# Will this change to a Trainium2 kernel pass its check?

The kernel runs 3 model parts in a row (sana, mpt1b, qwenmoe) on the 8 cores of one Trainium2 chip. It is written with Tile and Bass and kept as a source tree under src/, which a build step joins into one file. The check builds it, runs it in the instruction-level simulator with the race detector on, and compares the outputs with a reference. The source before the change passes.

## The change

~~~diff
--- a/src/common/arena.py
+++ b/src/common/arena.py
@@ -27,8 +27,8 @@
         for other, a, b, f, l in self.placed:
             assert hi <= a or b <= lo or last < f or l < first, f"{name} and {other} share bytes"
         self.placed.append((name, lo, hi, first, last))
-        self.made.append((self.nc.alloc_sbuf_tensor_at(name, list(shape), dtype, offset=self.base + lo), first, last))
-        return self.made[-1][0]
+        self.made.append(self.nc.alloc_sbuf_tensor_at(name, list(shape), dtype, offset=self.base + lo))
+        return self.made[-1]
 class Shelf:
     def __init__(self, arena, region, offset=0):
         self.arena, self.region, self.offset = arena, region, offset
--- a/src/common/banks.py
+++ b/src/common/banks.py
@@ -4,7 +4,6 @@
     def __init__(self, nc, es, i):
         self.t = es.enter_context(nc.psum_tensor(f"bank{i}", [128, 512], F32))
         self.free = ()
-        self.used = False
     @property
     def f32(self):
         return self.t[:]
@@ -18,6 +17,5 @@
         bank = self.banks[self.i % len(self.banks)]
         self.i += 1
         wait(pe, *bank.free)
-        bank.used = True
         return bank
 
--- a/src/common/env.py
+++ b/src/common/env.py
@@ -15,9 +15,6 @@
         self.wide = Ring(banks[4:8])
         self.stream = Stream(tc)
         self.exchange = Exchange(tc)
-    def begin(self):
-        for bank in self.banks:
-            bank.used = False
-    def tensors(self, first, last):
-        return [t[:] for t, a, b in self.arena.made if a <= last and b >= first] + [b.t[:] for b in self.banks if b.used]
+    def memory(self, names):
+        return [t[:] for t in (*self.arena.made, *(b.t for b in self.banks)) if t.name in names]
 
--- a/src/common/outputs.py
+++ b/src/common/outputs.py
@@ -27,7 +27,7 @@
         wait(self.e.nc.gpsimd, self.arrive.at(), self.sent.at())
 class Spread:
     def __init__(self, e, name):
-        self.e = e
+        self.e, self.buffers = e, []
         self.sent, self.arrive = Tick(e.tc, f"{name}_sent"), Tick(e.tc, f"{name}_here", fresh=True)
     def send(self, dst, src, ready):
         g = self.e.nc.gpsimd
@@ -35,6 +35,9 @@
         op = g.remote_dma_broadcast_einops(dst, src, remote_sem=self.arrive.sem, local_sem=self.sent.sem, repeat="R p n -> S p R n")
         self.arrive.n += op.ins.remote_sem_inc()
         self.sent.n += g.remote_dma_broadcast_local_sem_inc
+        self.buffers.append(dst)
     def finish(self):
-        wait(self.e.nc.gpsimd, self.arrive.at(), self.sent.at())
+        g = self.e.nc.gpsimd
+        wait(g, self.arrive.at(), self.sent.at())
+        g.clobber_nop([g.lower_ap(b) for b in self.buffers])
 
--- a/src/mpt1b/order.py
+++ b/src/mpt1b/order.py
@@ -6,8 +6,7 @@
     for i in range(8, 16, 2):
         prepare.load_up(e, m, k.ins, i, i + 2, [e.pe.at()])
     prepare.load_out(e, m, k.ins, [])
-    for i in range(8):
-        prepare.load_down(e, m, k.ins, i, k.free_sana)
+    down = lambda i: prepare.load_down(e, m, k.ins, i, [*k.free_sana, e.pe.at()])
     QK, T, S, X, here, M, C, x2 = {}, {}, {}, {}, {}, {}, {}, {}
     def scored(t):
         T[t] = qkv.turned(e, c, m, t, QK[t])
@@ -25,28 +24,34 @@
         C[t] = columns.centred(e, m, 3 + t, m.x2[:, t, :], y)
     send = lambda t: x2.__setitem__(t, columns.send(e, c, m, 3 + t, m.x2T[t], C[t]))
     residual(0)
+    down(0)
     mixed(2)
+    down(1)
     residual(1, lambda: send(0))
+    down(2)
     k.gw_up = prepare.fold(e, m, "up", [Gm])
     send(1)
     k.y0.finish()
     return x2, residual, send
 def mlp_tiles(k, x2, residual, send):
     e, c, m, q, gw = k.e, k.c, k.m, k.q, k.gw_up
+    for i in range(3, 8):
+        prepare.load_down(e, m, k.ins, i, [])
+    k.H = []
+    def hidden(t, *calls):
+        e.nc.scalar.preload_act_table_set(k.ROOTS)
+        k.H.append(mlp.hidden(e, c, m, t, x2[t], gw, columns.merged(e, c, m, 3 + t, x2[t]), calls))
+    hidden(0, lambda: residual(2))
     qprep.load_query(e, q, k.ins, [])
-    k.M = [columns.merged(e, c, m, 3, x2[0])]
-    k.H = [mlp.hidden(e, c, m, 0, x2[0], gw, k.M[0], [lambda: residual(2)])]
+    send(2)
+    hidden(1)
     for i in range(4):
         qprep.load_keys(e, q, k.ins, i, [])
+    part = mlp.parts(e, m, 0, mlp.turned(e, c, m, 0, k.H[0]))
     qprep.load_weights(e, q, k.ins, [e.pe.at()])
-    send(2)
-    e.nc.scalar.preload_act_table_set(k.ROOTS)
-    k.M += [columns.merged(e, c, m, 3 + t, x2[t]) for t in (1, 2)]
-    k.H.append(mlp.hidden(e, c, m, 1, x2[1], gw, k.M[1]))
-    qprep.load_values(e, q, k.ins, [e.pe.at()])
+    hidden(2)
+    qprep.load_values(e, q, k.ins, [])
     qprep.load_out(e, q, k.ins, [])
-    part = mlp.parts(e, m, 0, mlp.turned(e, c, m, 0, k.H[0]))
-    k.H.append(mlp.hidden(e, c, m, 2, x2[2], gw, k.M[2]))
     k.read = [e.pe.at()]
     return last(k, 0, part)
 def last(k, t, here):
--- a/src/schedule.py
+++ b/src/schedule.py
@@ -40,10 +40,12 @@
     def first(self):
         self.x2 = mpt1b.attention(self, sana.tail(self, *sana.attention(self)))
     def second(self):
+        y = mpt1b.mlp_tiles(self, *self.x2)
+        self.tokens = tokens.handed_over(self.e, self.c, self.q, self.m.y1, y)
+    def third(self):
         e, c, m, q = self.e, self.c, self.m, self.q
-        x = tokens.handed_over(e, c, q, m.y1, mpt1b.mlp_tiles(self, *self.x2))
         e.nc.scalar.preload_act_table_set(self.ROOTS)
-        s, h = qwenmoe.Steps(self, x), mmlp.turned(e, c, m, 1, self.H[1])
+        s, h = qwenmoe.Steps(self, self.tokens), mmlp.turned(e, c, m, 1, self.H[1])
         here = mmlp.parts(e, m, 1, h, [[], [s.keys], [s.keys], [s.project]])
         h = mmlp.turned(e, c, m, 2, self.H[2])
         self.part = mmlp.parts(e, m, 2, h, [[s.query, s.score], [s.soften], [s.weigh], [s.mix]])
@@ -51,7 +53,7 @@
         self.y2.send(q.y2_all[:], q.y2[:], [qattend.output(e, c, q, s.here)])
         self.y1[0].finish()
         self.y2.finish()
-    def third(self):
+    def fourth(self):
         mpt1b.last(self, 2, self.part)
         self.y1[1].finish()
         self.e.exchange.finish()
@@ -60,31 +62,34 @@
         for engine in (nc.tensor, nc.scalar, nc.vector, nc.gpsimd, nc.sync):
             engine.drain().then_inc(sem, 1)
         return 5
+def store_y0(tc, k, out):
+    y0, q = out[:, :].rearrange("(t p) d -> p t d", p=128), tc.nc.sync
+    with tc.If(q.partition_id() == 0):
+        for r in range(8):
+            part = k.y0.buf[r - 1, :, :].rearrange("p (t n) -> p t n", t=4) if r else k.p.y0[:]
+            q.dma_start(out=y0[:, :, 256 * r:256 * r + 256], in_=part[:, :, 0:256])
+            q.dma_start(out=y0[:, :, 2048 + 24 * r:2072 + 24 * r], in_=part[:, :, 256:280])
+def section(tc, k, name, body):
+    done, end = {}, tc.alloc_semaphore(f"end_{name}")
+    with tc.tile_critical(name=name, done=done):
+        block = tc.nc.cur_bb.bb
+        first = len(block.instructions)
+        body()
+        operands = [getattr(a, "bass_ap", None) for i in block.instructions[first:] for a in (*i.ins, *i.outs)]
+        done[end, k.end(end)] = k.e.memory({a.tensor.name for a in operands if a is not None})
 def run(tc, ins, outs):
-    nc = tc.nc
+    q = tc.nc.sync
     with ExitStack() as es:
         k = Stack(tc, es, ins)
         with tc.tile_critical(name="first"):
             k.start()
             k.first()
-        y0 = outs[0][:, :].rearrange("(t p) d -> p t d", p=128)
-        with tc.If(nc.sync.partition_id() == 0):
-            for r in range(8):
-                part = k.y0.buf[r - 1, :, :].rearrange("p (t n) -> p t n", t=4) if r else k.p.y0[:]
-                nc.sync.dma_start(out=y0[:, :, 256 * r:256 * r + 256], in_=part[:, :, 0:256])
-                nc.sync.dma_start(out=y0[:, :, 2048 + 24 * r:2072 + 24 * r], in_=part[:, :, 256:280])
-        y1 = lambda t: nc.sync.dma_start(out=outs[1][128 * t:128 * t + 128, :].rearrange("p (r n) -> p r n", r=8), in_=k.m.y1_all[t][:])
-        done, end = {}, tc.alloc_semaphore("end2")
-        with tc.tile_critical(name="second", done=done):
-            k.e.begin()
-            k.second()
-            done[end, k.end(end)] = k.e.tensors(4, 6)
+        section(tc, k, "second", k.second)
+        store_y0(tc, k, outs[0])
+        y1 = lambda t: q.dma_start(out=outs[1][128 * t:128 * t + 128, :].rearrange("p (r n) -> p r n", r=8), in_=k.m.y1_all[t][:])
+        section(tc, k, "third", k.third)
         y1(0), y1(1)
-        nc.sync.dma_start(out=outs[2][:, :].rearrange("p (r n) -> p r n", r=8), in_=k.q.y2_all[:])
-        done, end = {}, tc.alloc_semaphore("end3")
-        with tc.tile_critical(name="third", done=done):
-            k.e.begin()
-            k.third()
-            done[end, k.end(end)] = k.e.tensors(7, 7)
+        q.dma_start(out=outs[2][:, :].rearrange("p (r n) -> p r n", r=8), in_=k.q.y2_all[:])
+        section(tc, k, "fourth", k.fourth)
         y1(2)
 
~~~

## Review

The change itself splits the kernel into four critical sections and derives the operand lists of the last three from instructions. How does src/schedule.py build the sections and their end semaphores before the change?

~~~text
$ cat -n src/schedule.py | sed -n '1,80p'
1	from contextlib import ExitStack
2	from src.common.arena import Shelf
3	from src.common.consts import Consts
4	from src.common.env import Env
5	from src.common.gains import Gains
6	from src.common.outputs import Home, Spread
7	from src.mpt1b import mlp as mmlp, order as mpt1b, prepare as mprep
8	from src.mpt1b.plan import Plan as MptPlan
9	from src.qwenmoe import attend as qattend, order as qwenmoe, tokens
10	from src.qwenmoe.plan import Plan as QwenPlan
11	from src.sana import order as sana, prepare
12	from src.sana.loads import Slices
13	from src.sana.plan import Plan as SanaPlan
14	FIRST = ("sana_g_a", "sana_b_a")
15	MORE = ("sana_g_m", "sana_b_m", "mpt1b_g_a", "mpt1b_g_m", "qwenmoe_g_a")
16	class Stack:
17	    ROOTS = "natural_log_exp_and_others"
18	    def __init__(self, tc, es, ins):
19	        self.ins, self.e = ins, Env(tc, es)
20	        self.shelf = Shelf(self.e.arena, "S")
21	        self.y0, self.y2 = Home(self.e, "y0", [128, 4 * 280]), Spread(self.e, "y2")
22	        self.y1 = [Spread(self.e, f"y1_{i}") for i in range(2)]
23	    def start(self):
24	        e, ins = self.e, self.ins
25	        e.nc.scalar.preload_act_table_set(self.ROOTS)
26	        self.c = Consts(e, self.shelf)
27	        self.gains, self.more = (Gains(e, self.shelf, n, [(v, ins[v]) for v in vs], l) for n, vs, l in (("gains", FIRST, 0), ("more_gains", MORE, 6)))
28	        p = self.p = SanaPlan(e, self.shelf)
29	        self.m, self.q = MptPlan(e, self.shelf, p.mine), QwenPlan(e)
30	        self.q.ident16 = self.c.ident[0:16, 0:16]
31	        prepare.first_loads(e, p, ins, self.gains)
32	        self.more.load(e, p.more_rows, p.more_ends, "pool")
33	        prepare.late_loads(e, p, ins)
34	        here = Slices(e.nc, e.nc.gpsimd)
35	        mprep.small_loads(e, self.m, ins, here)
36	        prepare.small_loads(e, p, ins, here)
37	        mprep.load_attention(e, self.m, ins)
38	        prepare.clear(e, p)
39	        mprep.start(e, self.m)
40	    def first(self):
41	        self.x2 = mpt1b.attention(self, sana.tail(self, *sana.attention(self)))
42	    def second(self):
43	        e, c, m, q = self.e, self.c, self.m, self.q
44	        x = tokens.handed_over(e, c, q, m.y1, mpt1b.mlp_tiles(self, *self.x2))
45	        e.nc.scalar.preload_act_table_set(self.ROOTS)
46	        s, h = qwenmoe.Steps(self, x), mmlp.turned(e, c, m, 1, self.H[1])
47	        here = mmlp.parts(e, m, 1, h, [[], [s.keys], [s.keys], [s.project]])
48	        h = mmlp.turned(e, c, m, 2, self.H[2])
49	        self.part = mmlp.parts(e, m, 2, h, [[s.query, s.score], [s.soften], [s.weigh], [s.mix]])
50	        mpt1b.last(self, 1, here)
51	        self.y2.send(q.y2_all[:], q.y2[:], [qattend.output(e, c, q, s.here)])
52	        self.y1[0].finish()
53	        self.y2.finish()
54	    def third(self):
55	        mpt1b.last(self, 2, self.part)
56	        self.y1[1].finish()
57	        self.e.exchange.finish()
58	    def end(self, sem):
59	        nc = self.e.nc
60	        for engine in (nc.tensor, nc.scalar, nc.vector, nc.gpsimd, nc.sync):
61	            engine.drain().then_inc(sem, 1)
62	        return 5
63	def run(tc, ins, outs):
64	    nc = tc.nc
65	    with ExitStack() as es:
66	        k = Stack(tc, es, ins)
67	        with tc.tile_critical(name="first"):
68	            k.start()
69	            k.first()
70	        y0 = outs[0][:, :].rearrange("(t p) d -> p t d", p=128)
71	        with tc.If(nc.sync.partition_id() == 0):
72	            for r in range(8):
73	                part = k.y0.buf[r - 1, :, :].rearrange("p (t n) -> p t n", t=4) if r else k.p.y0[:]
74	                nc.sync.dma_start(out=y0[:, :, 256 * r:256 * r + 256], in_=part[:, :, 0:256])
75	                nc.sync.dma_start(out=y0[:, :, 2048 + 24 * r:2072 + 24 * r], in_=part[:, :, 256:280])
76	        y1 = lambda t: nc.sync.dma_start(out=outs[1][128 * t:128 * t + 128, :].rearrange("p (r n) -> p r n", r=8), in_=k.m.y1_all[t][:])
77	        done, end = {}, tc.alloc_semaphore("end2")
78	        with tc.tile_critical(name="second", done=done):
79	            k.e.begin()
80	            k.second()
~~~

The lines showed the first section without a done argument, the second with done and the semaphore end2, and y0 stores between them; the diff shows its list as tensors(4, 6). What does the whole of src/mpt1b/order.py hold, whose load order the change moves?

~~~text
$ cat -n src/mpt1b/order.py | sed -n '1,80p'
1	from src.mpt1b import attend, columns, mlp, prepare, qkv
2	from src.qwenmoe import prepare as qprep
3	def attention(k, x):
4	    e, c, m = k.e, k.c, k.m
5	    Gm = prepare.make_G(e, m, k.more, "mpt1b_g_m", [m.G_read])
6	    for i in range(8, 16, 2):
7	        prepare.load_up(e, m, k.ins, i, i + 2, [e.pe.at()])
8	    prepare.load_out(e, m, k.ins, [])
9	    for i in range(8):
10	        prepare.load_down(e, m, k.ins, i, k.free_sana)
11	    QK, T, S, X, here, M, C, x2 = {}, {}, {}, {}, {}, {}, {}, {}
12	    def scored(t):
13	        T[t] = qkv.turned(e, c, m, t, QK[t])
14	        S[t] = [attend.scores(e, m, t, h, [T[t], k.alibi]) for h in range(2)]
15	    def mixed(t):
16	        X[t] = [attend.turned(e, c, m, t, h, S[t][h]) for h in range(2)]
17	        here[t] = attend.mixed(e, c, m, t, X[t])
18	    for t in range(3):
19	        M[t] = columns.merged(e, c, m, t, x[t])
20	        QK[t] = qkv.queries_keys(e, c, m, t, x[t], k.gw_qkv, M[t], [lambda: scored(t - 1)] if t else [])
21	        qkv.values(e, m, t, M[t], [lambda: mixed(t - 1)] if t else [])
22	    scored(2)
23	    def residual(t, *calls):
24	        y = attend.residual(e, m, t, k.p.y0[:, t + 1, 0:256], here[t], calls)
25	        C[t] = columns.centred(e, m, 3 + t, m.x2[:, t, :], y)
26	    send = lambda t: x2.__setitem__(t, columns.send(e, c, m, 3 + t, m.x2T[t], C[t]))
27	    residual(0)
28	    mixed(2)
29	    residual(1, lambda: send(0))
30	    k.gw_up = prepare.fold(e, m, "up", [Gm])
31	    send(1)
32	    k.y0.finish()
33	    return x2, residual, send
34	def mlp_tiles(k, x2, residual, send):
35	    e, c, m, q, gw = k.e, k.c, k.m, k.q, k.gw_up
36	    qprep.load_query(e, q, k.ins, [])
37	    k.M = [columns.merged(e, c, m, 3, x2[0])]
38	    k.H = [mlp.hidden(e, c, m, 0, x2[0], gw, k.M[0], [lambda: residual(2)])]
39	    for i in range(4):
40	        qprep.load_keys(e, q, k.ins, i, [])
41	    qprep.load_weights(e, q, k.ins, [e.pe.at()])
42	    send(2)
43	    e.nc.scalar.preload_act_table_set(k.ROOTS)
44	    k.M += [columns.merged(e, c, m, 3 + t, x2[t]) for t in (1, 2)]
45	    k.H.append(mlp.hidden(e, c, m, 1, x2[1], gw, k.M[1]))
46	    qprep.load_values(e, q, k.ins, [e.pe.at()])
47	    qprep.load_out(e, q, k.ins, [])
48	    part = mlp.parts(e, m, 0, mlp.turned(e, c, m, 0, k.H[0]))
49	    k.H.append(mlp.hidden(e, c, m, 2, x2[2], gw, k.M[2]))
50	    k.read = [e.pe.at()]
51	    return last(k, 0, part)
52	def last(k, t, here):
53	    y = mlp.summed(k.e, k.c, k.m, t, here)
54	    k.y1[t // 2].send(k.m.y1_all[t][:], k.m.y1[:, t, :], [y])
55	    return y
~~~

Which regions and lifetimes does the plan of mpt1b give the down weights and y1 gathers?

~~~text
$ cat -n src/mpt1b/plan.py | sed -n '1,80p'
1	from src.common.arena import Shelf
2	from src.common.consts import BF, F32, P
3	from src.mpt1b.config import COLS, D, HIDDEN, HT, KT, T, TILES
4	LAST = (3, 3, 3, 4, 4, 5)
5	class Plan:
6	    def __init__(self, e, small, mine):
7	        a, self.mine = e.arena, mine
8	        self.w_qkv = a.place("mw_qkv", "M", 0, [P, KT, 3 * COLS], BF, 0, 3)
9	        self.w_o = a.place("mw_o", "M", 24576, [P, KT, COLS], BF, 0, 4)
10	        self.w_up = a.place("mw_up", "D", 20736, [P, KT, HIDDEN], BF, 1, 5)
11	        self.w_down = a.place("mw_down", "E", 0, [P, HT, D], BF, 3, 6)
12	        self.xT = [a.place(f"mxT{t}", "XT", 4608 * (5 + t), [P, KT, P], BF, 3, 3) for t in range(TILES)]
13	        self.x2T = [a.place(f"mx2T{t}", "XT", 4608 * (5 + t), [P, KT, P], BF, 4, 4 + t // 2) for t in range(TILES)]
14	        self.mixT = [a.place(f"mmixT{t}", "XT", 4608 * (1 + t), [P, KT, P], BF, 3, 3 + t // 2) for t in range(TILES)]
15	        self.got = [a.place(f"mgot{t}", "XT", 4608 * (1 + t), [P, 8, COLS], BF, 4 + t // 2, 5 + t) for t in range(TILES)]
16	        self.y1_all = [a.place(f"y1_all{t}", "XT", 4608 * i, [P, 8, COLS], BF, 5 + t, 6 + t // 2) for t, i in enumerate((5, 1, 7))]
17	        self.part = [a.place(f"mpart{i}", "XT", 4608 * 4 * i, [P, D], BF, 4, 6) for i in range(2)]
18	        s, end = Shelf(a, "D", 8192), Shelf(a, "D", 53504)
19	        self.qkN = [s.put(f"mqkN{i}", [P, 2 * COLS], BF, 3, 3) for i in range(2)]
20	        self.vN = s.put("mvN", [P, TILES, COLS], BF, 3, 3)
21	        self.qkT = s.put("mqkT", [P, 4, T], BF, 3, 3)
22	        self.s = [s.put(f"ms{h}", [P, T], F32, 3, 3) for h in range(2)]
23	        self.p = [s.put(f"mp{h}", [P, T], BF, 3, 3) for h in range(2)]
24	        self.bias = end.put("mbias", [P, 2, T], F32, 1, 3)
25	        self.pT = [x.put(f"mpT{h}", [P, T], BF, 3, 3) for h, x in enumerate((s, end))]
26	        self.gap, self.hide = (a.place(f"m{n}", "D", 8192 + at, [P, w], F32, 1, 1) for n, at, w in (("gap", 0, T), ("hide", 1536, P)))
27	        s = Shelf(a, "D", 8192)
28	        self.hid = [s.put(f"mhid{i}", [P, HIDDEN], BF, 4, 6) for i in range(2)]
29	        self.hidT = [s.put(f"mhidT{i}", [P, HT, P], BF, 4, 6) for i in range(2)]
30	        s = small
31	        self.x2 = s.put("mx2", [P, TILES, COLS], F32, 3, 7)
32	        self.y1 = s.put("my1", [P, TILES, COLS], BF, 5, 7)
33	        self.xc = [s.put(f"mxc{i}", [P, COLS], BF, 2, 3 + i) for i in range(2)]
34	        self.own = s.put("mown", [P, 2, COLS], BF, 0, 4)
35	        self.slope_bf = s.put("mslope_bf", [P, 2], BF, 0, 2)
36	        self.slope = s.put("mslope", [P, 4], F32, 0, 2)
37	        self.stat = [s.put(f"mstat{i}", [P, 8], F32, 2, 3 + i // 5) for i in range(2 * TILES)]
38	        self.stats = [s.put(f"mstats{i}", [P, 8, 8], F32, 2, LAST[i]) for i in range(2 * TILES)]
39	        self.tmp = [s.put(f"mtmp{i}", [P, 8], F32, 2, LAST[i]) for i in range(2 * TILES)]
40	        self.red = [s.put(f"mred{h}", [P, 8], F32, 3, 3) for h in range(2)]
41	        self.md = [s.put(f"mmd{i}", [P, P], BF, 0, 4 + i // 2) for i in range(TILES)]
42	        self.rows = [s.put(f"mrows{i}", [P, P], BF, 2, LAST[i]) for i in range(2 * TILES)]
43	        self.G = s.put("mG", [P, 17, 32], BF, 0, 3)
44	        s = Shelf(a, "W", 24576)
45	        self.gw_qkv = s.put("mgw_qkv", [P, 3 * COLS], BF, 3, 3)
46	        self.gw_up = s.put("mgw_up", [P, HIDDEN], BF, 3, 5)
~~~

The plan puts mw_down in region E for phases 3 to 6. The change makes Spread.finish issue a clobber over destination buffers. What do Home and Spread in src/common/outputs.py do at present?

~~~text
$ cat -n src/common/outputs.py | sed -n '1,60p'
1	from concourse.replica_groups import get_cc_xor_peer_info
2	from src.common.consts import BF
3	from src.common.ticks import Tick, wait
4	ENGINES = 8
5	def few(mask):
6	    bits = [i for i in range(16) if mask >> i & 1][:ENGINES]
7	    assert len(bits) == ENGINES
8	    return sum(1 << i for i in bits)
9	class Home:
10	    def __init__(self, e, name, shape):
11	        self.e, self.buf = e, e.nc.dram_tensor(f"{name}_all", [7, *shape], BF)
12	        self.sent, self.arrive = Tick(e.tc, f"{name}_sent"), Tick(e.tc, f"{name}_here", fresh=True)
13	    def send(self, src, ready):
14	        g = self.e.nc.gpsimd
15	        wait(g, *ready)
16	        for arm in g.switch_core_id(n=128):
17	            r = arm.logical % 8
18	            if r:
19	                peer = get_cc_xor_peer_info(arm.logical, r)
20	                g.remote_dma(self.buf[r - 1, :, :], src, self.arrive.sem, self.sent.sem, peer.peer_pid, peer.peer_routing_id, few(peer.peer_dma_mask))
21	                g.sem_inc(self.arrive.sem, 7 * ENGINES)
22	            else:
23	                g.sem_inc(self.sent.sem, ENGINES)
24	        self.sent.n += ENGINES
25	        self.arrive.n += 7 * ENGINES
26	    def finish(self):
27	        wait(self.e.nc.gpsimd, self.arrive.at(), self.sent.at())
28	class Spread:
29	    def __init__(self, e, name):
30	        self.e = e
31	        self.sent, self.arrive = Tick(e.tc, f"{name}_sent"), Tick(e.tc, f"{name}_here", fresh=True)
32	    def send(self, dst, src, ready):
33	        g = self.e.nc.gpsimd
34	        wait(g, *ready)
35	        op = g.remote_dma_broadcast_einops(dst, src, remote_sem=self.arrive.sem, local_sem=self.sent.sem, repeat="R p n -> S p R n")
36	        self.arrive.n += op.ins.remote_sem_inc()
37	        self.sent.n += g.remote_dma_broadcast_local_sem_inc
38	    def finish(self):
39	        wait(self.e.nc.gpsimd, self.arrive.at(), self.sent.at())
~~~

The mlp_tiles lines load query, keys, weights, values and output weights; the change moves some of these loads and empties the wait list of load_values. In which regions and phases does src/qwenmoe/plan.py place those weights?

~~~text
$ cat -n src/qwenmoe/plan.py | sed -n '1,70p'
1	from src.common.arena import Shelf
2	from src.common.consts import BF, F32, P
3	from src.qwenmoe.config import B, COLS, KT, PAIRS, S
4	class Plan:
5	    def __init__(self, e):
6	        a = e.arena
7	        self.keys = a.place("qkeys", "W", 0, [P, PAIRS, 2, P], BF, 4, 6)
8	        self.w_q = a.place("qw_q", "W", 16384, [P, KT, COLS], BF, 4, 6)
9	        self.w_kv = a.place("qw_kv", "M", 0, [P, KT, 2, COLS], BF, 4, 6)
10	        self.vals = a.place("qvals", "M", 16384, [P, PAIRS, 2, P], BF, 5, 6)
11	        self.w_o = a.place("qw_o", "D", 0, [P, KT, COLS], BF, 4, 6)
12	        s = Shelf(a, "W", 28160)
13	        self.b3 = s.put("qb3", [B, 3 * COLS], BF, 4, 6)
14	        self.cs = s.put("qcs", [B, 2, 64], BF, 4, 6)
15	        s = Shelf(a, "D", 16384)
16	        self.qkv = s.put("qqkv", [B, 3 * COLS], F32, 4, 6)
17	        self.mine = s.put("qmine", [P, 2, B], BF, 4, 6)
18	        self.xT = s.put("qxT", [P, KT, B], BF, 4, 6)
19	        self.mixT = s.put("qmixT", [P, KT, B], BF, 4, 6)
20	        s = Shelf(a, "D", 53504)
21	        self.rot = s.put("qrot", [B, 4, 2, 64], F32, 4, 6)
22	        self.sin = s.put("qsin", [B, 4, 2, 64], F32, 4, 6)
23	        s = Shelf(a, "D", 20736)
24	        self.xg = s.put("qxg", [P, KT, B], BF, 6, 6)
25	        self.sq = s.put("qsq", [P, KT, B], BF, 6, 6)
26	        self.sc = s.put("qsc", [B, 2, S + 1], F32, 6, 6)
27	        self.st = s.put("qst", [P, 2, 2, B], F32, 6, 6)
28	        self.pT = s.put("qpT", [P, 2, 2, B], BF, 6, 6)
29	        self.qb = s.put("qqb", [B, 2, P], BF, 6, 6)
30	        self.qT = s.put("qqT", [P, 2, B], BF, 6, 6)
31	        self.red = s.put("qred", [B, 16], F32, 6, 6)
32	        self.p = s.put("qp", [B, 2, S + 1], F32, 6, 6)
33	        self.pb = s.put("qpb", [B, 2, S + 2], BF, 6, 6)
34	        self.vn = s.put("qvn", [B, 2, P], BF, 6, 6)
35	        self.dg = s.put("qdg", [B, 2, B], BF, 6, 6)
36	        self.y2 = s.put("qy2", [B, COLS], BF, 6, 6)
37	        self.mix = s.put("qmix", [P, 2, B], BF, 6, 6)
38	        self.y2_all = a.place("y2_all", "XT", 4608 * 6, [B, 8, COLS], BF, 6, 6)
~~~

The qwen plan puts qw_kv in region M at 0, qvals in M at 16384, qw_q and qkeys in region W. The calls of the hidden function now pass through an inner helper. What does src/mpt1b/mlp.py do in hidden, turned, parts and summed?

~~~text
$ cat -n src/mpt1b/mlp.py | sed -n '1,80p'
1	from src.common.consts import ACT, ALU
2	from src.common.project import project
3	from src.common.ticks import wait
4	from src.common.turn import turn
5	from src.mpt1b.columns import rows
6	from src.mpt1b.config import COLS, HT, ROWS, TILES
7	def hidden(e, c, m, t, arrived, gw, marks, meanwhile=()):
8	    nc, pe, s, r = e.nc, e.nc.tensor, e.nc.scalar, []
9	    i = TILES + t
10	    e.stream.wait(pe, *m.up_loads)
11	    wait(pe, arrived)
12	    for half in range(2):
13	        lo = 512 * half
14	        bank = e.acc.take(pe)
15	        def closing():
16	            wait(pe, gw, r[0])
17	            return [(m.rows[i][:], m.gw_up[:, lo:lo + 512])]
18	        last = project(pe, bank.f32, lambda k: m.x2T[t][:, k, :], lambda k: m.w_up[:, k, lo:lo + 512], ROWS, closing,
19	                       meanwhile if half else [lambda: r.append(rows(e, c, m, i, marks))])
20	        wait(s, (e.pe, e.pe.mark(last)), marks[1], m.hid_free[t % 2])
21	        k = e.act.mark(s.activation(out=m.hid[t % 2][:, lo:lo + 512], in_=bank.f32, func=ACT.Gelu_apprx_tanh, scale=m.tmp[i][:, 3:4]))
22	        bank.free = ((e.act, k),)
23	    return e.act, k
24	def turned(e, c, m, t, ready):
25	    hid = m.hid[t % 2]
26	    bank, mark = turn(e, c, [(hid[:, 128 * j:128 * j + 128], 128) for j in range(HT)], [ready])
27	    m.hid_free[t % 2] = mark
28	    v = e.nc.vector
29	    wait(v, mark, m.hidT_free[t % 2])
30	    k = e.dve.mark(v.tensor_copy(m.hidT[t % 2][:].rearrange("p j t -> p (j t)"), bank.bf16))
31	    bank.free = ((e.dve, k),)
32	    return e.dve, k
33	def parts(e, m, t, ready, between=((),) * 4):
34	    nc, pe = e.nc, e.nc.tensor
35	    e.stream.wait(pe, *m.down_loads)
36	    part, marks = m.part[t % 2], []
37	    wait(pe, ready)
38	    slot = e.exchange.slot()
39	    for n in range(4):
40	        for call in between[n]:
41	            call()
42	        bank = e.acc.take(pe)
43	        for k in range(HT):
44	            last = pe.matmul(bank.f32, m.hidT[t % 2][:, k, :], m.w_down[:, k, 512 * n:512 * n + 512], start=k == 0, stop=k == HT - 1)
45	        mark = e.pe.mark(last)
46	        eng, tick, copy = (nc.scalar, e.act, nc.scalar.copy) if n % 2 else (nc.vector, e.dve, nc.vector.tensor_copy)
47	        wait(eng, (e.pe, mark), m.part_free[t % 2])
48	        k = tick.mark(copy(part[:, 512 * n:512 * n + 512], bank.f32))
49	        bank.free = ((tick, k),)
50	        marks.append((tick, k))
51	    m.hidT_free[t % 2] = (e.pe, mark)
52	    here = e.exchange.send(f"part{t}", [(m.got[t][:], part[:], "rearrange", "R p (S n) -> S p R n")], slot, marks[2:])
53	    m.part_free[t % 2] = e.exchange.sent[slot].at()
54	    return here
55	def summed(e, c, m, t, arrived):
56	    nc, pe, v = e.nc, e.nc.tensor, e.nc.vector
57	    wait(pe, arrived)
58	    bank = e.acc.take(pe)
59	    out = bank.f32[:, 0:COLS]
60	    for r in range(8):
61	        last = pe.matmul(out, c.ident[:], m.got[t][:, r, :], start=r == 0, stop=r == 7)
62	    wait(v, (e.pe, e.pe.mark(last)))
63	    k = e.dve.mark(v.tensor_tensor(out=m.y1[:, t, :], in0=out, in1=m.x2[:, t, :], op=ALU.add))
64	    bank.free = ((e.dve, k),)
65	    return e.dve, k
~~~

The mlp lines wait for the down loads through the stream. How does Stream.put queue a load, and which waits does it set?

~~~text
$ cat -n src/common/stream.py | sed -n '1,28p'
1	from src.common.ticks import wait
2	DEPTH = 8
3	class Queue:
4	    def __init__(self, tc, engine, name, depth=DEPTH):
5	        self.engine, self.turn = engine, 0
6	        self.ring = [[tc.alloc_semaphore(f"{name}{i}"), 0] for i in range(depth)]
7	    def next(self):
8	        slot = self.ring[self.turn % len(self.ring)]
9	        self.turn += 1
10	        if slot[1]:
11	            self.engine.wait_ge(*slot)
12	        return slot
13	class Stream:
14	    def __init__(self, tc):
15	        nc = tc.nc
16	        self.queues = {"sp": Queue(tc, nc.sync, "load"), "pool": Queue(tc, nc.gpsimd, "small", 4)}
17	        self.landed = {}
18	    def put(self, name, pairs, after=(), queue="sp", piece=512):
19	        q = self.queues[queue]
20	        slot = q.next()
21	        wait(q.engine, *after)
22	        for out, in_ in pairs:
23	            q.engine.dma_start(out=out, in_=in_, max_dma_last_dim=piece).then_inc(slot[0], 16)
24	            slot[1] += 16
25	        self.landed[name] = tuple(slot)
26	    def wait(self, engine, *names):
27	        for name in names:
28	            engine.wait_ge(*self.landed[name])
~~~

The order lines show residual called inside hidden. Which banks, tiles and waits does src/mpt1b/attend.py use in mixed and residual?

~~~text
$ cat -n src/mpt1b/attend.py | sed -n '1,56p'
1	from src.common.consts import ACT, ALU
2	from src.common.project import project
3	from src.common.ticks import wait
4	from src.common.turn import turn
5	from src.mpt1b.config import ROWS, SCALE, T
6	def scores(e, m, t, h, ready):
7	    nc, v, s, n = e.nc, e.nc.vector, e.nc.scalar, 128 * (t + 1)
8	    wait(nc.tensor, *ready)
9	    bank = e.side.take(nc.tensor)
10	    mark = e.pe.mark(nc.tensor.matmul(bank.f32[:, 0:n], m.qkT[:, h, 128 * t:n], m.qkT[:, 2 + h, 0:n], start=True, stop=True))
11	    low, total, inv = (m.red[h][:, i:i + 1] for i in range(3))
12	    wait(v, (e.pe, mark), m.p_free[h])
13	    k = e.dve.mark(v.tensor_tensor_reduce(out=m.s[h][:, 0:n], in0=bank.f32[:, 0:n], in1=m.bias[:, h, T - n:T], scale=-SCALE, scalar=3.0e38,
14	                                          op0=ALU.add, op1=ALU.min, accum_out=low))
15	    bank.free = ((e.dve, k),)
16	    wait(s, (e.dve, k))
17	    a = e.act.mark(s.activation(out=m.p[h][:, 0:n], in_=m.s[h][:, 0:n], func=ACT.Exp, bias=low, scale=-1.0, accum_out=total))
18	    wait(v, (e.act, a))
19	    k = e.dve.mark(v.reciprocal(out=inv, in_=total))
20	    wait(v, (e.dve, k))
21	    return e.dve, e.dve.mark(v.tensor_scalar(out=m.p[h][:, 0:n], in0=m.p[h][:, 0:n], scalar1=inv, scalar2=None, op0=ALU.mult))
22	def turned(e, c, m, t, h, ready):
23	    n = 128 * (t + 1)
24	    bank, mark = turn(e, c, [(m.p[h][:, 128 * j:128 * j + 128], 128) for j in range(t + 1)], [ready])
25	    m.p_free[h] = mark
26	    eng, tick, copy = (e.nc.scalar, e.act, e.nc.scalar.copy) if h else (e.nc.vector, e.dve, e.nc.vector.tensor_copy)
27	    wait(eng, mark, m.pT_free[h])
28	    k = tick.mark(copy(m.pT[h][:, 0:n], bank.bf16[:, 0:n]))
29	    bank.free = ((tick, k),)
30	    return tick, k
31	def mixed(e, c, m, t, ready):
32	    nc, pe = e.nc, e.nc.tensor
33	    bank = e.acc.take(pe)
34	    for h in range(2):
35	        wait(pe, ready[h])
36	        for j in range(t + 1):
37	            last = pe.matmul(bank.f32[:, 128 * h:128 * h + 128], m.vN[:, j, 128 * h:128 * h + 128], m.pT[h][:, 128 * j:128 * j + 128],
38	                             start=j == 0, stop=j == t)
39	        mark = e.pe.mark(last)
40	        m.pT_free[h] = (e.pe, mark)
41	    slot = e.exchange.slot(nc.scalar)
42	    wait(nc.scalar, (e.pe, mark))
43	    k = e.act.mark(nc.scalar.copy(m.mine[slot][:], bank.f32[:, 0:256].rearrange("p (h t) -> p h t", h=2)))
44	    bank.free = ((e.act, k),)
45	    return e.exchange.send(f"mmix{t}", [(m.mixT[t][:], m.mine[slot][:], "repeat", "R p j t -> S p (R j) t")], slot, [(e.act, k)])
46	def residual(e, m, t, y0, arrived, meanwhile=()):
47	    nc, v = e.nc, e.nc.vector
48	    e.stream.wait(nc.tensor, "m_o")
49	    wait(nc.tensor, arrived)
50	    bank = e.acc.take(nc.tensor)
51	    out = bank.f32[:, 0:256]
52	    last = project(nc.tensor, out, lambda k: m.mixT[t][:, k, :], lambda k: m.w_o[:, k, :], ROWS, (), meanwhile)
53	    wait(v, (e.pe, e.pe.mark(last)))
54	    k = e.dve.mark(v.tensor_tensor(out=m.x2[:, t, :], in0=out, in1=y0, op=ALU.add))
55	    bank.free = ((e.dve, k),)
56	    return e.dve, k
~~~

The down loads take their waits from free_sana, which guards region E. Where does src/sana/order.py set free_sana, and what does it cover?

~~~text
$ cat -n src/sana/order.py | sed -n '1,62p'
1	from src.mpt1b import columns, prepare as mprep
2	from src.qwenmoe import prepare as qprep
3	from src.sana import inputs, mix, mlp, prepare, qkv, state
4	def attention(k):
5	    e, c, p, m = k.e, k.c, k.p, k.m
6	    T, A, qT, N = {}, {}, {}, {}
7	    head = lambda n, t, *calls: A.__setitem__((n, t), qkv.head_columns(e, c, p, n, t, T[t], calls))
8	    normed = lambda t: N.__setitem__(t, inputs.normed(e, c, p, t))
9	    ready = lambda t: T.__setitem__(t, inputs.turned(e, c, p, k.gains, t, N[t]))
10	    normed(0), k.gains.turn(e, c), normed(1)
11	    ready(0), ready(1), normed(2), head("k", 0), head("k", 1)
12	    k.more.turn(e, c)
13	    G = prepare.make_G(e, p, k.more)
14	    ready(2), normed(3), head("k", 2), head("v", 0), head("v", 1, lambda: ready(3))
15	    mprep.load_up(e, m, k.ins, 0, 8, [(e.dve, N[3])])
16	    head("v", 2), head("k", 3), head("v", 3)
17	    here = {}
18	    divided = lambda t: N.__setitem__(t, state.divided(e, p, t, [A["q", t], ksum]))
19	    turned = lambda t: qT.__setitem__(t, state.queries(e, c, p, t, N[t]))
20	    mixed = lambda t: here.__setitem__(t, mix.mixed(e, p, t, [bd, qT[t]]))
21	    head("q", 0)
22	    bd, ksum = state.states(e, c, p, [A["k", 3], A["v", 3]])
23	    divided(0)
24	    head("q", 1, lambda: turned(0))
25	    divided(1)
26	    head("q", 2, lambda: mixed(0), lambda: turned(1))
27	    divided(2)
28	    head("q", 3, lambda: mixed(1), lambda: turned(2))
29	    divided(3)
30	    k.phase0 = [e.pe.at()]
31	    e.stream.wait(e.nc.tensor, "s_b_out")
32	    mixed(2)
33	    k.gw = mlp.fold_up(e, p, [G])
34	    turned(3)
35	    return here, lambda: mixed(3)
36	def tail(k, here, mixed):
37	    e, c, p, m = k.e, k.c, k.p, k.m
38	    e.stream.wait(e.nc.vector, "s_xo", "m_own")
39	    C, x2, M, H, hid, x = {}, {}, {}, {}, {}, {}
40	    send = lambda t: x2.__setitem__(t, mlp.send_residual(e, c, p, t, C[t]))
41	    for t in range(4):
42	        C[t] = mlp.residual(e, c, p, t, here[t], [lambda: send(t - 1)] if t else [mixed])
43	    k.alibi = mprep.alibi(e, m, k.phase0)
44	    M = {t: mlp.merged(e, c, p, t, x2[t]) for t in range(2)}
45	    sent = lambda t: hid.__setitem__(t, mlp.send_hidden(e, c, p, t, H[t]))
46	    for t in range(4):
47	        H[t] = mlp.hidden(e, c, p, t, x2[t], k.gw, M[t], [lambda: sent(t - 1)] if t else [lambda: send(3)])
48	        if t == 1:
49	            e.nc.scalar.preload_act_table_set(k.ROOTS)
50	            M |= {t: mlp.merged(e, c, p, t, x2[t]) for t in (2, 3)}
51	    Ga = mprep.make_G(e, m, k.more, "mpt1b_g_a", [])
52	    gone = lambda t: x.__setitem__(t, columns.send(e, c, m, t, m.xT[t], C[t]))
53	    for t in range(4):
54	        y = mlp.output(e, c, p, t, hid[t], [lambda: gone(t - 2)] if t > 1 else [lambda: sent(3)] if t == 0 else [])
55	        if t > 0:
56	            C[t - 1] = columns.centred(e, m, t - 1, p.y0[:, t, 0:256], y)
57	    e.nc.scalar.preload_act_table_set(k.ROOTS)
58	    k.free_sana = [e.pe.at(), e.act.at(), e.dve.at(), *(s.at() for s in e.exchange.sent)]
59	    k.gw_qkv = mprep.fold(e, m, "qkv", [Ga])
60	    gone(2)
61	    k.y0.send(p.y0[:].rearrange("p t n -> p (t n)"), [y])
62	    return x
~~~

The order lines close several reuse hazards: free_sana waits stay ahead of the later down loads on the sp queue, and load_weights still waits for the PE after residual(2). Do the docs describe the done argument, the critical section and clobber_nop?

~~~text
$ grep -rnE 'tile_critical|clobber|done=' docs
(library or docs, not printed)
~~~

The grep placed rules on done in the docs page on Tile from line 118 to 180. What does a section with done guarantee, and what do operands or left-out tensors imply?

~~~text
$ cat -n docs/trainium-docs/programming-models/02-tile.md | sed -n '112,184p'
(library or docs, not printed)
~~~

What does src/qwenmoe/order.py wait for when it first writes the tiles laid over mw_up?

~~~text
$ cat -n src/qwenmoe/order.py | sed -n '1,22p'
1	from src.qwenmoe import attend, prepare, rope, tokens
2	class Steps:
3	    def __init__(self, k, x):
4	        self.k, self.x, self.turned = k, x, []
5	    def keys(self):
6	        for _ in range(4):
7	            self.turned.append(prepare.turn_keys(self.k.e, self.k.c, self.k.q, len(self.turned)))
8	    def project(self):
9	        e, c, q, k = self.k.e, self.k.c, self.k.q, self.k
10	        ready, root = tokens.scaled(e, c, q, k.more, self.x, k.read)
11	        rope.own_score(e, q, rope.rotated(e, q, tokens.projected(e, q, ready, root)))
12	    def query(self):
13	        self.qT = rope.query(self.k.e, self.k.c, self.k.q)
14	    def score(self):
15	        self.st = attend.scores(self.k.e, self.k.q, self.turned[6:], self.qT)
16	    def soften(self):
17	        e, c, q = self.k.e, self.k.c, self.k.q
18	        self.p, self.diag = attend.softened(e, q, [attend.turned_scores(e, c, q, self.st), q.own])
19	    def weigh(self):
20	        self.pT = attend.weights(self.k.e, self.k.c, self.k.q, self.p)
21	    def mix(self):
22	        self.here = attend.mixed(self.k.e, self.k.q, self.diag, self.pT)
~~~

The last result showed that the project step passes k.read to tokens.scaled. That the operand scan of section sees each instruction is likely, not closed.

## Verdict

1. The change moves the down loads, hidden(1) and part 0, splits the second section, stores y0 later, and lists done tensors from operands.
2. Region E: free_sana still stands ahead of the down loads on the sp queue. All eight are put before parts(0) waits for them.
3. Region M: qvals overlaps mw_o. load_weights waits for the PE after hidden(0), which contains residual(2), and load_values follows on the same queue.
4. Remote writes: got0 overlaps mixT0, and y1_all1 overlaps got0. Peers reach these sends only after this core's residual(0), and after its part 1, which follows summed(0) on the PE. y1_all0 overlaps x2T0, read in hidden(0) ahead of part 0. y2_all overlaps x2T1, read in hidden(1) ahead of handed_over.
5. Queues: the sp waits name earlier PE marks, so no cycle was found. qxg over mw_up still waits for k.read, taken after hidden(2).
6. y0: y0.finish stands in the first section, which drains.
7. The risk that weighs most is a y1 or y2 store ahead of peers' writes. finish waits for arrival, then clobber_nop names the buffers, so the section's end value covers them. Whether the operand scan sees each instruction stays open; a tensor left out would likely keep the drains with a warning. Likely it passes.

Forecast: passes.

## The check

~~~text
tile_stack_sana_mpt1b_qwenmoe.py: 39 modules, 1480 lines
Relative error of output 0 in the simulator: 2.710e-03
Relative error of output 1 in the simulator: 4.012e-03
Relative error of output 2 in the simulator: 4.808e-03
1 passed
~~~

## What the pass rests on

The check passed with the three outputs within tolerance, so the change holds; it does not show which order carries it. The change dropped the PE wait of load_values and leaves the one of load_weights ahead of it. Is that wait what protects mw_o?

The PE wait of load_weights in mlp_tiles also guards load_values, which now has an empty wait list and follows on the sp queue. qvals lies in region M at 16384 and covers mw_o at 24576, which residual(2) reads on the PE inside hidden(0). Without the wait, the last PE mark that sp waits for is that of down(2), taken before residual(2). The ring waits name loads only. The q_vals DMA is then unordered with the PE reads of mw_o, and the race detector should report it. qw_kv lies over mw_qkv, whose reads precede down(1).

~~~diff
--- a/src/mpt1b/order.py
+++ b/src/mpt1b/order.py
@@ -48,7 +48,7 @@
     for i in range(4):
         qprep.load_keys(e, q, k.ins, i, [])
     part = mlp.parts(e, m, 0, mlp.turned(e, c, m, 0, k.H[0]))
-    qprep.load_weights(e, q, k.ins, [e.pe.at()])
+    qprep.load_weights(e, q, k.ins, [])
     hidden(2)
     qprep.load_values(e, q, k.ins, [])
     qprep.load_out(e, q, k.ins, [])
~~~

The build should succeed and the run likely ends in a data race: the sp queue's DMA write of qvals against a PE matmul read of mw_o in residual(2), both in region M.

~~~text
tile_stack_sana_mpt1b_qwenmoe.py: 39 modules, 1480 lines
E   concourse.bass_interp.WorkerRaceCondition: Worker process crashed during simulation: 2 (exit code 1), 4 (exit code 1), 5 (exit code 1), 6 (exit code 1), 8 (exit code 1)
E   Worker 2 raised bass_rust.RaceCondition: Single-core race (core 1)
E   READ(timed_kernel/mw_o_196) without proper synchronization with prior op WRITE(timed_kernel/qvals_275) that updates load4 to 80, but this READ only waited on load4 >= 32. The prior op is SDMA packets on HWDGE queue of SP (qSPDynamicHW) engines 0,1,2,3,4,5,6,7,8,9,10,11,12,13,14,15 (#71 on engine 0).
E   Prior Instruction I-3041 :  SP DMACopy wait:S[load4]>=64 out=[dt.bfloat16@timed_kernel/qvals_275_set:[[8192, 128], [256, 32], [1, 256]]] in=[dt.bfloat16@qwenmoe_v_past_set:[[256, 128], [32768, 32], [1, 256]]] queue=qSPDynamicHW mode=Copy oob_is_err=True cce_op=AluOpType.bypass single_packet=False ant_dge_precooked=True  update:S[load4]+=16 layer=timed_kernel
E   Current Instruction I-2768 :  PE Matmult wait:S[t_act]>=73 out=[dt.float32@bank1_set:[[512, 128], [1, 256]]] in=[dt.bfloat16@timed_kernel/mw_o_196_set:[[4096, 128], [1, 256]], dt.bfloat16@timed_kernel/mmixT2_207_set:[[2048, 128], [1, 128]]] start_tensor_calc=True stop_tensor_calc=False tile_size=(128, 128) tile_position=(0, 0)  layer=timed_kernel
E   Prior WRITE AP: PhysicalAccessPattern(ap=[[8192, 128], [256, 32], [1, 256]], offset=0, dtype=dt.bfloat16, dynamic_ap_info=None, memref='timed_kernel/qvals_275', memsetref='timed_kernel/qvals_275_set', shape_register=None, bass_ap=None)
E   Current READ AP: PhysicalAccessPattern(ap=[[4096, 128], [1, 256]], offset=0, dtype=dt.bfloat16, dynamic_ap_info=None, memref='timed_kernel/mw_o_196', memsetref='timed_kernel/mw_o_196_set', shape_register=None, bass_ap=None)
E   Shadow view of prior WRITE:1346
E   Shadow view of current READ:1247
E   Prior Instruction Traceback:
E     File "test_sim_stack_sana_mpt1b_qwenmoe.py", line 1161, in test_tile_stack_sana_mpt1b_qwenmoe
E       _rtest()
E     File "test_sim_stack_sana_mpt1b_qwenmoe.py", line 867, in test_tile_stack_sana_mpt1b_qwenmoe
E       _ret = tile_stack_sana_mpt1b_qwenmoe_kernel(tc, ins, outs)
E     File "src/main.py:11, in tile_stack_sana_mpt1b_qwenmoe_kernel
E       schedule__run(tc, ins, outs)
E     File "src/schedule.py:87, in schedule__run
E       schedule__section(tc, k, "second", k.second)
E     File "src/schedule.py:77, in schedule__section
E       body()
E     File "src/schedule.py:43, in second
E       y = mpt1b_order__mlp_tiles(self, *self.x2)
E     File "src/mpt1b/order.py:53, in mpt1b_order__mlp_tiles
E       qwenmoe_prepare__load_values(e, q, k.ins, [])
E     File "src/qwenmoe/prepare.py:20, in qwenmoe_prepare__load_values
E       e.stream.put("q_vals", [qwenmoe_prepare__cache(q.vals[:], I["qwenmoe_v_past"][:, :, :, :])], after)
E     File "src/common/stream.py:23, in put
E       q.engine.dma_start(out=out, in_=in_, max_dma_last_dim=piece).then_inc(slot[0], 16)
E   Current Instruction Traceback:
E     File "test_sim_stack_sana_mpt1b_qwenmoe.py", line 1161, in test_tile_stack_sana_mpt1b_qwenmoe
E       _rtest()
E     File "test_sim_stack_sana_mpt1b_qwenmoe.py", line 867, in test_tile_stack_sana_mpt1b_qwenmoe
E       _ret = tile_stack_sana_mpt1b_qwenmoe_kernel(tc, ins, outs)
E     File "src/main.py:11, in tile_stack_sana_mpt1b_qwenmoe_kernel
E       schedule__run(tc, ins, outs)
E     File "src/schedule.py:87, in schedule__run
E       schedule__section(tc, k, "second", k.second)
E     File "src/schedule.py:77, in schedule__section
E       body()
E     File "src/schedule.py:43, in second
...
E     File "src/common/project.py:7, in common_project__project
E       last = pe.matmul(out, lhs(k)[0:r], rhs(k)[0:r], start=k == 0, stop=k == n - 1 and not more)
E   caused by RuntimeError: in instruction I-2768: OpDebugInfo(OpDebugInfoData { op_name: None, tensorizer_id: None, filename: Some("tile_stack_sana_mpt1b_qwenmoe.py"), lineno: Some(456), bass_funcname: Some("common_project__project"), kernel_name: Some("test_tile_stack_sana_mpt1b_qwenmoe:timed_kernel"), 
E   (The other workers' errors are in this exception's `raised`, and on stderr.)
1 failed
~~~

## Why

In src/mpt1b/order.py the changed mlp_tiles gives load_values an empty wait list, although qvals overlaps mw_o in region M. load_weights, ahead of it on the sp queue, waits for a PE mark taken after hidden(0), whose nested residual(2) reads mw_o. With that wait emptied, worker 2 raised RaceCondition: the q_vals DMA, which updates load4 to 80, was not ordered with a PE matmul reading mw_o and mmixT2. That run bears out the role of the wait; the runs do not isolate the clobber_nop, the operand lists in section or the later y0 store. In the source before the change and in the version that passed, a wait for a PE mark taken after residual(2) stood ahead of the q_vals DMA on the sp queue; in the version that failed, none did.

Read before the verdict: src/schedule.py:1-80, src/mpt1b/order.py:1-80, src/mpt1b/plan.py:1-80, src/common/outputs.py:1-60, src/qwenmoe/plan.py:1-70, src/mpt1b/mlp.py:1-80, src/common/stream.py:1-28, src/mpt1b/attend.py:1-56, src/sana/order.py:1-62, docs/trainium-docs/programming-models/02-tile.md:112-184, src/qwenmoe/order.py:1-22.
